# Will this change to a Trainium2 kernel pass its check?

The kernel runs 3 model parts in a row (fnetl, yuan, dsdec) on the 8 cores of one Trainium2 chip. It is written with Tile and Bass and kept as a source tree under src/, which a build step joins into one file. The check builds it, runs it in the instruction-level simulator with the race detector on, and compares the outputs with a reference. The source before the change passes.

## The change

~~~diff
--- a/src/dsdec/loads.py
+++ b/src/dsdec/loads.py
@@ -15,11 +15,9 @@
     return Load(place, kit.arena[place], kit.arena[place][:], kit.ins[name][:, :, :].rearrange("(k p) h e -> p k (h e)", k=KC))
 def first(kit):
     a, ins, out = kit.arena, kit.ins, []
-    for b in (2, 0, 1):
-        out += sequence(kit, b)
-    out += angles(kit) + [latent(kit, "WUK", "dsdec_w_uk"), latent(kit, "WUV", "dsdec_w_uv")]
-    out += layout.load(kit, "WQ3", "dsdec_w_q") + layout.load(kit, "WKV", "dsdec_w_kv")
-    return out + [Load("GCR", a["GCR"], a["GCR"][:, :], ins["dsdec_g_c"][:].unsqueeze(0).to_broadcast([3, 512]))]
+    out += sequence(kit, 2) + sequence(kit, 0) + angles(kit) + [latent(kit, "WUK", "dsdec_w_uk")]
+    out += layout.load(kit, "WQ3", "dsdec_w_q") + layout.load(kit, "WKV", "dsdec_w_kv") + sequence(kit, 1)
+    return out + [latent(kit, "WUV", "dsdec_w_uv"), Load("GCR", a["GCR"], a["GCR"][:, :], ins["dsdec_g_c"][:].unsqueeze(0).to_broadcast([3, 512]))]
 def rest(kit):
     a, ins = kit.arena, kit.ins
     out = layout.paired(layout.load(kit, "WG3", "dsdec_w_gate", 4), layout.load(kit, "WU3", "dsdec_w_up", 4))
--- a/src/fnetl/loads.py
+++ b/src/fnetl/loads.py
@@ -13,6 +13,6 @@
         for place, name in (("CD", "fnetl_cos_d"), ("SD", "fnetl_sin_d")):
             rows = ins[name][:, :].rearrange("(k p) f -> p k f", k=KP)
             out.append(Load(f"{place}{k}", a[place], a[place][:, k : k + 2, :], rows[:, k : k + 2, :]))
-    out += [constants.load_of(kit, "TABF", constants.tables())] + layout.load(kit, "WU1", "fnetl_w_m0up", 2)
+    out += layout.load(kit, "WU1", "fnetl_w_m0up", 2) + [constants.load_of(kit, "TABF", constants.tables())]
     return out + layout.load(kit, "WD1", "fnetl_w_m0down", 2)
 
--- a/src/fnetl/stage_ffn.py
+++ b/src/fnetl/stage_ffn.py
@@ -7,8 +7,7 @@
 GELU, ALU = mybir.ActivationFunctionType.Gelu_apprx_tanh, mybir.AluOpType
 ALL = 8 * HALF
 BIAS_BANK = 7
-EVEN_BANKS, AHEAD = (5, 6, 7, 0, 1, 2, 3, 4), 4
-FIRST_FOLDS = 4
+EVEN_BANKS, AHEAD = (5, 6, 7, 0, 1, 2, 3, 4), 6
 def residual(kit):
     nc, a, dve, pool = kit.nc, kit.arena, kit.dve, kit.pool
     both = a["STAT"][:, 0:KD]
@@ -83,25 +82,26 @@
 def even_up(kit):
     nc, a, pe, act, dve = kit.nc, kit.arena, kit.pe, kit.act, kit.dve
     with kit.section("fnetl_even_up") as s:
-        folds = FoldHalves(kit, ("WK", range(KD)), ("WQ", range(FIRST_FOLDS)))
-        up(kit, EVEN, (4, 5, 6, 7), lambda m: folds.steps(3))
-        kit.stream.feed(until="WV", after=(pe, 3))
+        folds = FoldHalves(kit, ("WK", range(KD)))
+        up(kit, EVEN, (4, 5, 6, 7), lambda m: folds.steps(2))
+        kit.stream.feed(until="WQ", after=(pe, 3))
         nc.scalar.preload_act_table_set(norm.TABLES)
         s.ends_all(pe, act)
         s.last()
         s.ends(pe, *a.get("IN1", "WU1"))
-        s.ends(act, *a.get("H1", "STAT", "WK", "WQ", "FOLD", "YGA"))
-        s.ends(dve, *a.get("YGA", "WK", "WQ", "FOLD"))
-def even_down_ahead(kit):
-    for m in range(0, AHEAD, 2):
+        s.ends(act, *a.get("H1", "STAT", "WK", "FOLD", "YGA"))
+        s.ends(dve, *a.get("YGA", "WK", "FOLD"))
+def even_down_ahead(kit, first, last):
+    for m in range(first, last, 2):
         pair = (m, m + 1)
         down_products(kit, EVEN, pair, [kit.arena.bank(EVEN_BANKS[n], ALL) for n in pair])
 def even_down(kit):
     a, pe, act, dve = kit.arena, kit.pe, kit.act, kit.dve
     with kit.section("fnetl_even_down") as s:
-        folds = FoldHalves(kit, ("WQ", range(FIRST_FOLDS, KD)))
-        down(kit, s, EVEN, EVEN_BANKS, made=AHEAD, meanwhile=lambda m: folds.steps(1))
-        kit.stream.feed(until="UP1:0", after=(pe, 2))
+        folds = FoldHalves(kit, ("WQ", range(KD)))
+        folds.steps(2)
+        down(kit, s, EVEN, EVEN_BANKS, made=AHEAD, meanwhile=lambda m: folds.steps(2))
+        kit.stream.feed(until="UP0:1", after=(pe, 1))
         s.ends_all(pe, act, dve)
         s.last()
         s.ends(pe, *a.get("H1", "WD1"))
--- a/src/fnetl/stage_norm.py
+++ b/src/fnetl/stage_norm.py
@@ -14,10 +14,10 @@
     with kit.section("fnetl_norm") as s:
         full = summed(kit, s, ODD, "SUM0", (0, 1))
         banks, sums = [[a.bank(bank, 4 * HALF)] for bank in (0, 1)], [a.bank(bank, HALF) for bank in (2, 3)]
-        count, rate = norm.centered(kit, full, banks, sums, vec(kit, "fnetl_g_b0"), tokens=HALF, meanwhile=lambda: stage_ffn.even_down_ahead(kit))
+        count, rate = norm.centered(kit, full, banks, sums, vec(kit, "fnetl_g_b0"), tokens=HALF, meanwhile=lambda: stage_ffn.even_down_ahead(kit, 0, 4))
         act.hold(nc.vector, count)
         dve.chain()
-        enter.run(kit, s, a["CV"][:, :, :HALF], rate, a.bank(4, HALF))
+        enter.run(kit, s, a["CV"][:, :, :HALF], rate, a.bank(4, HALF), lambda: stage_ffn.even_down_ahead(kit, 4, stage_ffn.AHEAD))
         s.last()
         s.ends(pe, *a.get("CB", "IDF", "X1R", "VB", "SQ", "SQ2", "ONES_B", "H1", "WD1"))
         s.ends(act, *a.get("VB", "VS", "CV", "SQ", "LNR", "Y0T", "EPS", "SQ2"))
--- a/src/fnetl/stage_rows.py
+++ b/src/fnetl/stage_rows.py
@@ -8,7 +8,7 @@
 def partial(kit):
     nc, a = kit.nc, kit.arena
     with kit.section("fnetl_dft") as s:
-        kit.stream.feed(until="TABF")
+        kit.stream.feed(until="WU1:0")
         rank = nc.scalar.partition_id()
         rows = kit.ins["fnetl_x"][bass.ds(rank // 2 * (2 * ROWS), 2 * ROWS), :].rearrange("(w p) f -> p w f", w=2)
         kit.stream.aside(nc.scalar, [constants.own_masks(kit, rank * 128), Load("XH", a["XH"], a["XH"][:], rows)], 0)
@@ -24,7 +24,7 @@
 def run(kit):
     nc, a, pe, act, dve, pool = kit.nc, kit.arena, kit.pe, kit.act, kit.dve, kit.pool
     with kit.section("fnetl_rows") as s:
-        kit.stream.feed(until="WU1:1", after=(pool, pool.tick(nc.gpsimd.nop())))
+        kit.stream.feed(until="TABF", after=(pool, pool.tick(nc.gpsimd.nop())))
         banks, full = dft.whole_sums(kit, s, lambda: constants.turn_vectors(kit, 5))
         count, rate = norm.centered(kit, full, banks, [a.bank(4, 80), a.bank(7, 80)], vec(kit, "fnetl_g_a0"), tokens=ROWS)
         act.hold(nc.vector, count)
--- a/src/yuan/enter.py
+++ b/src/yuan/enter.py
@@ -9,7 +9,7 @@
     dve.tick(nc.vector.tensor_tensor(cv, cv, norm.over(rate, KZ), MULT))
     dve.chain()
     return [dve.tick(nc.vector.tensor_tensor(out, cv, norm.along(vec(kit, "fnetl_b_b0"), ROWS), ADD)) for out in outs]
-def run(kit, s, cv, rate, total):
+def run(kit, s, cv, rate, total, meanwhile):
     nc, a, pe, act, dve = kit.nc, kit.arena, kit.pe, kit.act, kit.dve
     squares, z = a["SQ2"][:, 0:KZ, :], part_of(a["Y0T"][:], ODD)
     sent, made = scaled(kit, cv, rate, a["ZR"][:], z)
@@ -17,6 +17,7 @@
     dve.hold(nc.scalar, made)
     act.hold(nc.tensor, act.tick(nc.scalar.activation(squares, z, ACTF.Square)))
     pe.hold(nc.scalar, pe.tick(norm.column_sum(kit, total, squares)))
+    meanwhile()
     norm.inverse_rms(kit, total, ROWS, 1024, place=a["LNZ"])
     s.ends(act, a["LNZ"])
 
--- a/src/yuan/loads.py
+++ b/src/yuan/loads.py
@@ -8,7 +8,7 @@
         for c, name in enumerate(("yuan_cos", "yuan_sin"))
     ]
 def plan(kit):
-    out = layout.load(kit, "WK", "yuan_w_k") + layout.load(kit, "WQ", "yuan_w_q") + angles(kit)
+    out = layout.load(kit, "WK", "yuan_w_k") + angles(kit) + layout.load(kit, "WQ", "yuan_w_q")
     return out + layout.load(kit, "WV", "yuan_w_v") + gate_up(kit, 0)[:2] + layout.load(kit, "WO", "yuan_w_o")
 def gate_up(kit, half):
     gate, up = (layout.load(kit, f"{place}{half}", name, 2, 8 * half) for place, name in (("GATE", "yuan_w_gate"), ("UP", "yuan_w_up")))
~~~

## Review

The diff raises AHEAD from 4 to 6 in src/fnetl/stage_ffn.py, moves folds of WQ, and calls even_down_ahead from two places. How do down_products, down and FoldHalves use the banks EVEN_BANKS, the step counts and the waits in this file?

~~~text
$ cat -n src/fnetl/stage_ffn.py | sed -n '1,80p'
1	from concourse import mybir
2	from src.common import constants, evacuate, norm
3	from src.common.constants import vec
4	from src.common.layout import cols
5	from src.fnetl.config import EVEN, HALF, KD, KF, ODD, ROWS, part_of
6	from src.yuan.prepare import FoldHalves
7	GELU, ALU = mybir.ActivationFunctionType.Gelu_apprx_tanh, mybir.AluOpType
8	ALL = 8 * HALF
9	BIAS_BANK = 7
10	EVEN_BANKS, AHEAD = (5, 6, 7, 0, 1, 2, 3, 4), 4
11	FIRST_FOLDS = 4
12	def residual(kit):
13	    nc, a, dve, pool = kit.nc, kit.arena, kit.dve, kit.pool
14	    both = a["STAT"][:, 0:KD]
15	    dve.hold(nc.gpsimd, dve.tick(nc.vector.tensor_tensor(both, vec(kit, "fnetl_b_a0"), vec(kit, "fnetl_b_m0down"), ALU.add)))
16	    for part in (ODD, EVEN):
17	        x, rate = a["X1R"][:, part], part_of(a["LNR"][:, 80 : 80 + ROWS], part)
18	        pool.tick(nc.gpsimd.tensor_tensor(x, part_of(a["CV"][:], part), norm.over(rate, KD), ALU.mult))
19	        pool.chain()
20	        pool.tick(nc.gpsimd.tensor_tensor(x, x, norm.along(both, HALF), ALU.add))
21	def bias_of(kit):
22	    return kit.arena["STAT"][:, KD : KD + KF]
23	def hidden_bias(kit):
24	    nc, a, pe, dve = kit.nc, kit.arena, kit.pe, kit.dve
25	    column, sums = vec(kit, "fnetl_b_a0"), a.bank(BIAS_BANK, KF)
26	    for m in range(KF):
27	        for k in range(KD):
28	            ins = nc.tensor.matmul(sums[:, m : m + 1], a["WU1"][:, k, cols(m)], column[:, k : k + 1], start=k == 0, stop=k == KD - 1)
29	    pe.hold(nc.vector, pe.tick(ins))
30	    return dve.tick(nc.vector.tensor_tensor(bias_of(kit), sums, vec(kit, "fnetl_b_m0up"), ALU.add))
31	def up(kit, part, banks, meanwhile=None):
32	    nc, a, pe, act = kit.nc, kit.arena, kit.pe, kit.act
33	    got, out = a[f"IN{part}"][:].rearrange("p r (k t) -> p r k t", k=KD), a["H1"][:, :, ALL * part : ALL * part + ALL]
34	    filled = []
35	    for m in range(KF):
36	        for k in range(KD):
37	            ins = nc.tensor.matmul(a.bank(banks[m], ALL), a["WU1"][:, k, cols(m)], got[:, :, k, :], start=k == 0, stop=k == KD - 1)
38	            if m == k == 0:
39	                pe.tick(ins)
40	        full = pe.tick(ins)
41	        if meanwhile:
42	            meanwhile(m)
43	        pe.hold(nc.scalar, full)
44	        filled.append(act.tick(nc.scalar.activation(out[:, m, :], a.bank(banks[m], ALL), GELU, bias=bias_of(kit)[:, m : m + 1])))
45	    return filled
46	def down_products(kit, part, blocks, outs, filled=None):
47	    nc, a = kit.nc, kit.arena
48	    hidden = a["H1"][:, :, ALL * part : ALL * part + ALL]
49	    for i, ks in enumerate((range(KF // 2), range(KF // 2, KF))):
50	        done = []
51	        if filled and blocks[0] == 0:
52	            kit.stream.hold(nc.tensor, f"WD1:{i}")
53	        for m, out in zip(blocks, outs):
54	            for k in ks:
55	                if filled and m == 0:
56	                    kit.act.hold(nc.tensor, filled[k])
57	                ins = nc.tensor.matmul(out, a["WD1"][:, k, cols(m)], hidden[:, k, :], start=k == 0, stop=k == KF - 1)
58	            done.append(ins)
59	    return done
60	def down(kit, s, part, banks, filled=None, made=0, meanwhile=None):
61	    def product(blocks, outs):
62	        return down_products(kit, part, blocks, outs, filled)
63	    evacuate.by_receiver(kit, s, KD, banks, product, per_part=KD, tokens=HALF, part=part, made=made, after_pair=meanwhile)
64	def odd(kit):
65	    nc, a, pe, act, dve, pool = kit.nc, kit.arena, kit.pe, kit.act, kit.dve, kit.pool
66	    with kit.section("fnetl_ffn") as s:
67	        residual(kit)
68	        s.ends(pool, a["X1R"])
69	        bias_done = hidden_bias(kit)
70	        constants.cast_tables_rest(kit)
71	        s.ends(dve, *a.get("TABF", "CB"))
72	        nc.scalar.preload_act_table(GELU)
73	        kit.stream.feed(until="CSN", after=(pe, 2))
74	        dve.hold(nc.tensor, bias_done)
75	        filled = up(kit, ODD, (0, 1, 2, 3))
76	        down(kit, s, ODD, (4, 5, 6, 7, 0, 1, 2, 3), filled)
77	        s.ends_all(pe, act, dve)
78	        s.last()
79	        s.ends(pool, *a.get("CV", "STAT", "LNR"))
80	        s.ends(pe, *a.get("IN0", "H1", "WU1", "WD1", "VECB"))
~~~

Those lines show EVEN_BANKS entries 4 and 5 are banks 1 and 2, and made is passed to evacuate.by_receiver; FoldHalves lives in src/yuan/prepare.py. The norm in src/fnetl/stage_norm.py uses banks 0 to 3 too. Where are by_receiver, centered, FoldHalves, feed, hold, bank and enter.run defined and called?

~~~text
$ grep -rnE 'def (by_receiver|centered|column_sum|inverse_rms|feed|hold|bank|aside|load|ends|ends_all|last|steps|even_down|even_up)\b|class |enter\.run|even_down_ahead|FoldHalves\(|EVEN_BANKS' src
src/common/evacuate.py:2:def by_receiver(kit, s, blocks, banks, product, *, per_part, tokens, part=0, made=0, after_pair=None, after_part=None):
src/common/norm.py:8:def column_sum(kit, total, src, *, first=True, last=True):
src/common/norm.py:13:def inverse_rms(kit, total, tokens, width, rows=128, place=None):
src/common/norm.py:20:def centered(kit, full, banks, sums, gain, *, tokens, width=1024, places=("VB", "VS", "CV", "SQ"), rates=None, meanwhile=None):
src/common/section.py:1:class Section:
src/common/section.py:13:    def ends(self, line, *tensors):
src/common/section.py:15:    def ends_all(self, *lines):
src/common/section.py:20:    def last(self):
src/common/kit.py:6:class Kit:
src/common/arena.py:5:class Arena:
src/common/arena.py:30:    def bank(self, i, cols, *, rows=128, at=0, dtype=mybir.dt.float32):
src/common/lines.py:1:class Line:
src/common/lines.py:10:    def hold(self, engine, count=None):
src/common/stream.py:7:class Stream:
src/common/stream.py:22:    def feed(self, size=None, *, until=None, after=None):
src/common/stream.py:31:    def aside(self, engine, loads, lane):
src/common/stream.py:54:    def hold(self, engine, *keys):
src/common/layout.py:4:def load(kit, place, name, pieces=1, first=0):
src/common/exchange.py:7:class Part(NamedTuple):
src/common/exchange.py:28:class Exchange:
src/build.py:43:class Module:
src/build.py:112:            self.edit(n.lineno, line.index(n.name.encode(), line.index(b"class " if isinstance(n, ast.ClassDef) else b"def ", n.col_offset) + 4), n.name, self.prefix + n.name)
src/build.py:158:def load(name):
src/fnetl/stage_ffn.py:10:EVEN_BANKS, AHEAD = (5, 6, 7, 0, 1, 2, 3, 4), 4
src/fnetl/stage_ffn.py:83:def even_up(kit):
src/fnetl/stage_ffn.py:86:        folds = FoldHalves(kit, ("WK", range(KD)), ("WQ", range(FIRST_FOLDS)))
src/fnetl/stage_ffn.py:95:def even_down_ahead(kit):
src/fnetl/stage_ffn.py:98:        down_products(kit, EVEN, pair, [kit.arena.bank(EVEN_BANKS[n], ALL) for n in pair])
src/fnetl/stage_ffn.py:99:def even_down(kit):
src/fnetl/stage_ffn.py:102:        folds = FoldHalves(kit, ("WQ", range(FIRST_FOLDS, KD)))
src/fnetl/stage_ffn.py:103:        down(kit, s, EVEN, EVEN_BANKS, made=AHEAD, meanwhile=lambda m: folds.steps(1))
src/fnetl/stage_norm.py:17:        count, rate = norm.centered(kit, full, banks, sums, vec(kit, "fnetl_g_b0"), tokens=HALF, meanwhile=lambda: stage_ffn.even_down_ahead(kit))
src/fnetl/stage_norm.py:20:        enter.run(kit, s, a["CV"][:, :, :HALF], rate, a.bank(4, HALF))
src/dsdec/stage_queries.py:8:class Queries:
src/yuan/project.py:8:class Projection:
src/yuan/prepare.py:5:class FoldHalves:
src/yuan/prepare.py:8:    def steps(self, count):
src/yuan/attend.py:12:class Head:
src/yuan/attend.py:81:    folds = FoldHalves(kit, ("WV", range(KZ)))
~~~

The grep put by_receiver at src/common/evacuate.py line 2, and enter.run shows one caller, src/fnetl/stage_norm.py line 20, so its new argument breaks no other call. With made=6, how does by_receiver pick pairs, hold PE on bank reuse and call after_pair?

~~~text
$ cat -n src/common/evacuate.py | sed -n '1,40p'
1	from src.common import fold
2	def by_receiver(kit, s, blocks, banks, product, *, per_part, tokens, part=0, made=0, after_pair=None, after_part=None):
3	    nc, a, pe = kit.nc, kit.arena, kit.pe
4	    left = []
5	    for first in range(0, blocks, 2):
6	        pair, outs = (first, first + 1), []
7	        for m in pair:
8	            if m >= len(banks):
9	                line, count = left[m - len(banks)]
10	                line.hold(nc.tensor, count)
11	            outs.append(a.bank(banks[m % len(banks)], 8 * tokens))
12	        full = [pe.tick(ins) for ins in product(pair, outs)] if first >= made else [0, 0]
13	        for m, out, count in zip(pair, outs, full):
14	            line, engine = (kit.dve, nc.vector) if m % 2 else (kit.act, nc.scalar)
15	            copy = nc.vector.tensor_copy if m % 2 else nc.scalar.copy
16	            if count:
17	                pe.hold(engine, count)
18	            to = fold.part_view(kit, part + m // per_part, per_part)
19	            left.append((line, line.tick(copy(to[:, :, m % per_part, :], out.rearrange("p (s t) -> p s t", s=8)))))
20	        if after_pair:
21	            after_pair(first)
22	        if first % per_part == per_part - 2:
23	            whole = part + first // per_part
24	            s.ends(kit.act, a[f"OUT{whole}"])
25	            s.ends(kit.dve, a[f"OUT{whole}"])
26	            if after_part:
27	                after_part(whole)
~~~

The earlier grep put centered at src/common/norm.py line 20, with banks, sums and a meanwhile callback. When does the callback run, which engine reads banks 0 to 3, and does PE hold on those reads before banks 1 and 2 are written by the added pair?

~~~text
$ cat -n src/common/norm.py | sed -n '1,60p'
1	from concourse import mybir
2	ACTF, ALU = mybir.ActivationFunctionType, mybir.AluOpType
3	TABLES = "natural_log_exp_and_others"
4	def over(ap, blocks):
5	    return ap.unsqueeze(1).to_broadcast([ap.shape[0], blocks, ap.shape[1]])
6	def along(ap, tokens):
7	    return ap.unsqueeze(2).to_broadcast([ap.shape[0], ap.shape[1], tokens])
8	def column_sum(kit, total, src, *, first=True, last=True):
9	    blocks = src.shape[1]
10	    for m in range(blocks):
11	        ins = kit.nc.tensor.matmul(total, kit.arena["ONES_B"][:], src[:, m, :], start=first and m == 0, stop=last and m == blocks - 1)
12	    return ins
13	def inverse_rms(kit, total, tokens, width, rows=128, place=None):
14	    nc, act, lnr = kit.nc, kit.act, place or kit.arena["LNR"]
15	    second = lnr.shape[1] // 2
16	    log, rate = lnr[:rows, :tokens], lnr[:rows, second : second + tokens]
17	    act.tick(nc.scalar.activation(log, total, ACTF.Ln, bias=kit.arena["EPS"][:rows], scale=1.0 / width))
18	    act.chain()
19	    return act.tick(nc.scalar.activation(rate, log, ACTF.Exp, scale=-0.5)), rate
20	def centered(kit, full, banks, sums, gain, *, tokens, width=1024, places=("VB", "VS", "CV", "SQ"), rates=None, meanwhile=None):
21	    nc, a, pe, act, dve = kit.nc, kit.arena, kit.pe, kit.act, kit.dve
22	    vb, vs, cv, sq = a.get(*places)
23	    half = lambda t, h: t[:, 4 * h : 4 * h + 4, :tokens]
24	    def out(line, copy, to, h):
25	        step = 4 // len(banks[h])
26	        for i, bank in enumerate(banks[h]):
27	            at = 4 * h + step * i
28	            ins = copy(to[:, at : at + step, :tokens], bank.rearrange("p (m t) -> p m t", m=step))
29	        return line.tick(ins)
30	    pe.hold(nc.scalar, full[0])
31	    low = out(act, nc.scalar.copy, vb, 0)
32	    moved = out(act, nc.scalar.copy, vs, 0)
33	    pe.hold(nc.vector, full[1])
34	    high = out(dve, nc.vector.tensor_copy, vb, 1)
35	    out(dve, nc.vector.tensor_copy, vs, 1)
36	    act.hold(nc.tensor, low)
37	    column_sum(kit, sums[0], half(vb, 0), last=False)
38	    dve.hold(nc.tensor, high)
39	    pe.hold(nc.vector, pe.tick(column_sum(kit, sums[0], half(vb, 1), first=False)))
40	    act.hold(nc.vector, moved)
41	    dve.chain()
42	    for h in range(2):
43	        minus = nc.vector.scalar_tensor_tensor(half(cv, h), over(sums[0], 4), -1.0 / width, half(vs, h), ALU.mult, ALU.add)
44	        dve.hold(nc.scalar, dve.tick(minus))
45	        act.hold(nc.tensor, act.tick(nc.scalar.activation(half(sq, h), half(cv, h), ACTF.Square)))
46	        ins = column_sum(kit, sums[1], half(sq, h), first=h == 0, last=h == 1)
47	    pe.hold(nc.scalar, pe.tick(ins))
48	    if meanwhile:
49	        meanwhile()
50	    for h in range(2):
51	        act.hold(nc.vector, act.n - 1 + h)
52	        dve.tick(nc.vector.tensor_tensor(half(cv, h), half(cv, h), along(gain[:, 4 * h : 4 * h + 4], tokens), ALU.mult))
53	    return inverse_rms(kit, sums[1], tokens, width, place=rates)
~~~

by_receiver sets the count to 0 for made pairs, so lines 16 and 17 of src/common/evacuate.py give no PE wait for blocks 4 and 5 now; in centered, PE is held on ACT and DVE reads. In src/fnetl/stage_norm.py, what follows the callback of enter.run, and which waits remain for the added pair?

~~~text
$ cat -n src/fnetl/stage_norm.py | sed -n '1,40p'
1	from concourse import mybir
2	from src.common import fold, norm
3	from src.common.constants import vec
4	from src.fnetl import stage_ffn
5	from src.fnetl.config import EVEN, HALF, KD, ODD, ROWS, part_of
6	from src.yuan import enter
7	HALVES = (slice(0, 4 * HALF), slice(4 * HALF, 8 * HALF))
8	def summed(kit, s, part, place, banks):
9	    for h, bank in enumerate(banks):
10	        fold.start(kit, bank, kit.arena["X1R"][:, part, 4 * h : 4 * h + 4, :].rearrange("p m t -> p (m t)"))
11	    return [fold.receive(kit, s, place, bank, cols=HALVES[h], last=h == 1) for h, bank in enumerate(banks)]
12	def run(kit):
13	    nc, a, pe, act, dve = kit.nc, kit.arena, kit.pe, kit.act, kit.dve
14	    with kit.section("fnetl_norm") as s:
15	        full = summed(kit, s, ODD, "SUM0", (0, 1))
16	        banks, sums = [[a.bank(bank, 4 * HALF)] for bank in (0, 1)], [a.bank(bank, HALF) for bank in (2, 3)]
17	        count, rate = norm.centered(kit, full, banks, sums, vec(kit, "fnetl_g_b0"), tokens=HALF, meanwhile=lambda: stage_ffn.even_down_ahead(kit))
18	        act.hold(nc.vector, count)
19	        dve.chain()
20	        enter.run(kit, s, a["CV"][:, :, :HALF], rate, a.bank(4, HALF))
21	        s.last()
22	        s.ends(pe, *a.get("CB", "IDF", "X1R", "VB", "SQ", "SQ2", "ONES_B", "H1", "WD1"))
23	        s.ends(act, *a.get("VB", "VS", "CV", "SQ", "LNR", "Y0T", "EPS", "SQ2"))
24	        s.ends(dve, *a.get("VB", "VS", "CV", "LNR", "Y0T", "VECB"))
25	        s.ends_all(pe, act, dve)
26	def even(kit):
27	    nc, a, pe, act, dve = kit.nc, kit.arena, kit.pe, kit.act, kit.dve
28	    with kit.section("fnetl_norm_even") as s:
29	        full = summed(kit, s, EVEN, "SUME", (4, 5))
30	        banks, sums = [[a.bank(bank, 4 * HALF)] for bank in (4, 5)], [a.bank(bank, HALF) for bank in (6, 7)]
31	        norm.centered(kit, full, banks, sums, vec(kit, "fnetl_g_b0"), tokens=HALF, places=("VBE", "VSE", "CVE", "SQE"), rates=a["LNZ"])
32	        s.last()
33	        s.ends(pe, *a.get("CB", "IDF", "X1R", "VBE", "SQE", "ONES_B"))
34	        s.ends(act, *a.get("VBE", "VSE", "CVE", "SQE", "LNZ", "EPS"))
35	        s.ends(dve, *a.get("VBE", "VSE", "CVE", "VECB"))
36	        s.ends_all(pe, act, dve)
37	def even_scaled(kit):
38	    a, dve = kit.arena, kit.dve
39	    with kit.section("fnetl_even_scaled") as s:
40	        enter.scaled(kit, a["CVE"][:], a["LNZ"][:, HALF : 2 * HALF], part_of(a["Y0T"][:], EVEN))
~~~

The diff changes until keys of feed and, in even_down, the count in after, and the grep put feed at src/common/stream.py line 22. How do feed, hold and aside choose queues, order loads, place tiles and block, given the reordered plans?

~~~text
$ cat -n src/common/stream.py | sed -n '1,75p'
1	from collections import namedtuple
2	RING = 7
3	Load = namedtuple("Load", "key target dst src")
4	Ticket = namedtuple("Ticket", "section sem value")
5	def kilobytes(load):
6	    return load.dst.free_nbytes() / 1024
7	class Stream:
8	    def __init__(self, tc):
9	        self.nc = tc.nc
10	        self.sems = [tc.alloc_semaphore(f"stream_{i}") for i in range(RING)]
11	        self.counts = [0] * RING
12	        self.turn = 0
13	        self.section = None
14	        self.group = []
15	        self.pending, self.tickets = [], {}
16	        self.sides = [tc.alloc_semaphore(f"stream_side{i}") for i in range(2)]
17	    def enter(self, section):
18	        self.section, self.counts = section, [0] * RING
19	    def plan(self, *lists):
20	        for loads in lists:
21	            self.pending += loads
22	    def feed(self, size=None, *, until=None, after=None):
23	        if after:
24	            after[0].hold(self.nc.sync, after[1])
25	        if until:
26	            size = sum(map(kilobytes, self.pending[: 1 + max(i for i, x in enumerate(self.pending) if x.key == until)]))
27	        while self.pending and size >= kilobytes(self.pending[0]) - 0.01:
28	            load = self.pending.pop(0)
29	            size -= kilobytes(load)
30	            self.start(load)
31	    def aside(self, engine, loads, lane):
32	        for load in loads:
33	            engine.dma_start(load.dst, load.src).then_inc(self.sides[lane], 16)
34	        for load in loads:
35	            self.section.at(self.sides[lane], 16 * len(loads), (load.target,))
36	            self.tickets[load.key] = [Ticket(self.section, self.sides[lane], 16 * len(loads))]
37	    def start(self, load):
38	        engine = self.nc.sync
39	        if self.group and self.group[-1].key != load.key:
40	            self.close()
41	        i = self.turn % RING
42	        if not self.group and self.counts[i]:
43	            engine.wait_ge(self.sems[i], self.counts[i])
44	        engine.dma_start(load.dst, load.src).then_inc(self.sems[i], 16)
45	        self.counts[i] += 16
46	        self.group.append(load)
47	    def close(self):
48	        if self.group:
49	            i = self.turn % RING
50	            self.section.at(self.sems[i], self.counts[i], {id(load.target): load.target for load in self.group}.values())
51	            self.tickets.setdefault(self.group[0].key, []).append(Ticket(self.section, self.sems[i], self.counts[i]))
52	            self.group = []
53	            self.turn += 1
54	    def hold(self, engine, *keys):
55	        self.close()
56	        for ticket in (t for key in keys for t in self.tickets[key]):
57	            if ticket.section is self.section:
58	                engine.wait_ge(ticket.sem, ticket.value)
~~~

The order of stages between even_up, the norm and even_down decides which PE wait covers the made banks, and the lists given to the stream's plan decide load order. Where are the stages called, and where are stream.feed, stream.hold and stream.aside used across src?

~~~text
$ grep -rnE 'stage_[a-z]+\.[a-z_]+\(|stream\.(feed|hold|aside)|kit\.section\(|\.(even_up|even_down|run|odd|partial|plan|first|rest)\(kit' src
src/schedule.py:23:        fnetl_loads.plan(kit), yuan_loads.plan(kit), yuan_loads.gate_up(kit, 0)[2:], yuan_loads.gate_up(kit, 1),
src/schedule.py:24:        yuan_loads.down(kit), dsdec_loads.first(kit), dsdec_loads.rest(kit),
src/schedule.py:39:    stage_rows.partial(kit)
src/schedule.py:41:    stage_rows.run(kit)
src/schedule.py:43:    stage_ffn.odd(kit)
src/schedule.py:46:        stage_ffn.even_up(kit)
src/schedule.py:48:        stage_norm.run(kit)
src/schedule.py:50:        stage_ffn.even_down(kit)
src/schedule.py:55:        stage_attention.run(kit)
src/schedule.py:57:        stage_norm.even(kit)
src/schedule.py:58:        yuan_norm.run(kit)
src/schedule.py:60:        stage_norm.even_scaled(kit)
src/schedule.py:61:        stage_norm.rows(kit, 3)
src/schedule.py:63:        yuan_ffn.first(kit)
src/schedule.py:67:    yuan_ffn.run(kit)
src/schedule.py:73:    stage_cache.run(kit)
src/schedule.py:74:    stage_queries.first(kit)
src/schedule.py:75:    stage_queries.run(kit)
src/schedule.py:77:    stage_attend.run(kit)
src/schedule.py:80:    stage_out.run(kit)
src/schedule.py:86:        stage_finish.run(kit)
src/schedule.py:89:        dsdec_ffn.run(kit)
src/schedule.py:91:    dsdec_finish.run(kit)
src/common/constants.py:41:    kit.stream.aside(engine, loads, 1)
src/common/constants.py:52:    kit.stream.hold(nc.vector, "MASKS")
src/common/constants.py:60:    kit.stream.hold(nc.tensor, "VECR")
src/fnetl/stage_rows.py:10:    with kit.section("fnetl_dft") as s:
src/fnetl/stage_rows.py:11:        kit.stream.feed(until="TABF")
src/fnetl/stage_rows.py:14:        kit.stream.aside(nc.scalar, [constants.own_masks(kit, rank * 128), Load("XH", a["XH"], a["XH"][:], rows)], 0)
src/fnetl/stage_rows.py:26:    with kit.section("fnetl_rows") as s:
src/fnetl/stage_rows.py:27:        kit.stream.feed(until="WU1:1", after=(pool, pool.tick(nc.gpsimd.nop())))
src/fnetl/stage_ffn.py:52:            kit.stream.hold(nc.tensor, f"WD1:{i}")
src/fnetl/stage_ffn.py:66:    with kit.section("fnetl_ffn") as s:
src/fnetl/stage_ffn.py:73:        kit.stream.feed(until="CSN", after=(pe, 2))
src/fnetl/stage_ffn.py:85:    with kit.section("fnetl_even_up") as s:
src/fnetl/stage_ffn.py:88:        kit.stream.feed(until="WV", after=(pe, 3))
src/fnetl/stage_ffn.py:101:    with kit.section("fnetl_even_down") as s:
src/fnetl/stage_ffn.py:104:        kit.stream.feed(until="UP1:0", after=(pe, 2))
src/fnetl/dft.py:12:    kit.stream.hold(nc.tensor, "CT")
src/fnetl/dft.py:27:    nc, a, pe, act, dve, hold = kit.nc, kit.arena, kit.pe, kit.act, kit.dve, kit.stream.hold
(67 lines in all)
~~~

stage_norm.py line 20 and the diff put the added pair after the PE tick that ACT waits on, so its order against the copies rests on the section end; feed pops loads in order and hold skips tickets of other sections. What do ends, ends_all, last and section exit do about PE, ACT and DVE?

~~~text
$ cat -n src/common/section.py | sed -n '1,60p'
1	class Section:
2	    def __init__(self, kit, name):
3	        self.kit, self.done = kit, {}
4	        self.guard = kit.tc.tile_critical(name=name, done=self.done)
5	    def __enter__(self):
6	        for line in self.kit.lines:
7	            line.n = 0
8	        self.kit.arena.touched.clear()
9	        self.kit.arena.used.clear()
10	        self.kit.stream.enter(self)
11	        self.guard.__enter__()
12	        return self
13	    def ends(self, line, *tensors):
14	        self.at(line.sem, line.n, tensors)
15	    def ends_all(self, *lines):
16	        for line in lines:
17	            self.ends(line, *(self.kit.arena.banks[i] for i in sorted(self.kit.arena.touched)))
18	    def at(self, sem, value, tensors):
19	        self.done.setdefault((sem, value), []).extend(t[:] for t in tensors)
20	    def last(self):
21	        for line in self.kit.lines:
22	            if line.n:
23	                line.chain()
24	                line.tick(line.engine.nop())
25	                self.at(line.sem, line.n, ())
26	    def __exit__(self, *exc):
27	        self.kit.stream.close()
28	        listed = {t.name for tensors in self.done.values() for t in tensors}
29	        missing = {name for name in self.kit.arena.used if self.kit.arena.placed[name].name not in listed}
30	        assert exc[0] or not missing, f"done= leaves out {sorted(missing)}: the section would drain"
31	        for line in self.kit.lines:
32	            assert exc[0] or not line.n or (line.sem, line.n) in self.done, "last() is missing"
33	        return self.guard.__exit__(*exc)
~~~

last adds a chain and a ticked nop on each line that has ticked, and the done map ties banks 1 and 2 to that PE count. Pair 4 and 5 ends in matmuls with no tick, followed on PE by that nop. Do the libraries order a nop's increment after earlier matmuls of its engine?

~~~text
$ grep -rnE '\bnop\b.*(order|complet|retire|drain|wait|before|after|earlier)|(in.order|retire|complet)[a-z]*.*\b(engine|PE|matmul|instruction)s?\b.*(order|earlier|before|previous|prior|semaphore|increment)' docs
(library or docs, not printed)
~~~

The docs grep pointed to memories/02-psum.md lines 210 to 214: matmuls finish in program order (with a reserve on different tiles), but, unless strict ordering is forced, a sequencer nop's increment waits for the dispatch of earlier instructions, not their completion. From the earlier grep of src/schedule.py lines 48 and 50, what runs between the norm and even_down that could give ACT and DVE another wait on PE?

~~~text
$ cat -n src/schedule.py | sed -n '14,73p'
14	from src.yuan import stage_ffn as yuan_ffn
15	from src.yuan import stage_norm as yuan_norm
16	def spec():
17	    return {**fnetl_config.SPEC, **yuan_config.SPEC, **dsdec_config.SPEC}
18	def flat(t):
19	    return t[:].rearrange("p m t -> p (m t)")
20	def run(tc, ins, outs):
21	    kit = Kit(tc, ins, outs)
22	    kit.stream.plan(
23	        fnetl_loads.plan(kit), yuan_loads.plan(kit), yuan_loads.gate_up(kit, 0)[2:], yuan_loads.gate_up(kit, 1),
24	        yuan_loads.down(kit), dsdec_loads.first(kit), dsdec_loads.rest(kit),
25	    )
26	    fnetl(kit)
27	    yuan(kit)
28	    dsdec(kit)
29	    assert not kit.stream.pending, kit.stream.pending[0].key
30	def halves(kit, name):
31	    return (gather(flat(kit.arena[f"{name}{part}"]), kit.arena[f"IN{part}"][:]) for part in range(2))
32	def scatter_parts(kit):
33	    return (scatter(kit.arena[f"OUT{part}"][:], kit.arena[f"SUM{part}"][:]) for part in range(2))
34	def store(kit, engine, out, rows):
35	    for _ in kit.exchange.on_root([engine.engine]):
36	        engine.dma_start(out, rows)
37	def fnetl(kit):
38	    a, exchange = kit.arena, kit.exchange
39	    stage_rows.partial(kit)
40	    exchange.send(to_partner(lambda rank: a["PS"][:, 1 - rank % 2], a["PX"][:]))
41	    stage_rows.run(kit)
42	    exchange.send(*halves(kit, "X1B"))
43	    stage_ffn.odd(kit)
44	    with exchange.over(*a.get("SUM0", "GZ", "RATEZ", "SUME")):
45	        exchange.send(scatter(a["OUT0"][:], a["SUM0"][:]))
46	        stage_ffn.even_up(kit)
47	        prepare.turn_angles(kit, (2, 3))
48	        stage_norm.run(kit)
49	        exchange.send(gather(flat(a["ZR"]), a["GZ"][:]), gather(a["LNZ"][:, 40:80], a["RATEZ"][:]))
50	        stage_ffn.even_down(kit)
51	        exchange.send(scatter(a["OUT1"][:], a["SUME"][:]))
52	def yuan(kit):
53	    a, exchange, send = kit.arena, kit.exchange, kit.exchange.send
54	    with exchange.over(*a.get("SUM0", "SUM1", "IN0", "IN1", "RATE")):
55	        stage_attention.run(kit)
56	        send(*scatter_parts(kit))
57	        stage_norm.even(kit)
58	        yuan_norm.run(kit)
59	        exchange.start(*halves(kit, "H2T"), gather(a["LNR"][:, 80:120], a["RATE"][:]))
60	        stage_norm.even_scaled(kit)
61	        stage_norm.rows(kit, 3)
62	        exchange.arrive(1, block=True)
63	        yuan_ffn.first(kit)
64	        exchange.arrive()
65	    send(to_root(a["Y0R"][:80, :], a["Y0G"][:], lambda r: a["Y0G"][:, r, :]))
66	    store(kit, kit.nc.gpsimd, kit.outs[0][:, :].rearrange("(r p) f -> p r f", r=8), a["Y0G"][:])
67	    yuan_ffn.run(kit)
68	    last_rows = [gather(flat(a[f"P24{part}"]), a[f"GX{part}"][:]) for part in range(2)]
69	    rows = [scatter(a[f"OUT{part}"][:], a[f"IN{part}"][:]) for part in range(2)]
70	    send(*(x for pair in zip(last_rows, rows) for x in pair))
71	def dsdec(kit):
72	    nc, a, send = kit.nc, kit.arena, kit.exchange.send
73	    stage_cache.run(kit)
~~~

The section end uses Line.chain and Line.tick, and the stream's reordered keys need their readers. How do chain and tick count in src/common/lines.py terms, where are TABF, CSN, WQ, UP0 and UP1 held or fed, and what do other PE callbacks tick?

~~~text
$ grep -rnE 'TABF|CSN|feed\(|"UP|UP0|UP1|"W[QKV]"|def (chain|tick)|self\.n\b|wait_ge|WUV|"TABLES|meanwhile\(\)' src
src/common/norm.py:49:        meanwhile()
src/common/lines.py:5:        self.n = 0
src/common/lines.py:6:    def tick(self, instruction):
src/common/lines.py:8:        self.n += 1
src/common/lines.py:9:        return self.n
src/common/lines.py:11:        engine.wait_ge(self.sem, self.n if count is None else count)
src/common/lines.py:12:    def chain(self):
src/common/lines.py:13:        self.engine.wait_ge(self.sem, self.n)
src/common/stream.py:22:    def feed(self, size=None, *, until=None, after=None):
src/common/stream.py:43:            engine.wait_ge(self.sems[i], self.counts[i])
src/common/stream.py:58:                engine.wait_ge(ticket.sem, ticket.value)
src/common/constants.py:67:    kit.dve.tick(kit.nc.vector.tensor_copy(kit.arena["CB"][:, 128:WIDTH], kit.arena["TABF"][:]))
src/common/plan.py:50:    "TABF": ("C", 8768, (128, 316), f32),
src/common/plan.py:52:    "CSN": ("C", 11584, (80, 2, 4, 64), bf),
src/common/plan.py:78:    "UP0": ("A", 11008, (128, 8, 688), bf),
src/common/plan.py:80:    "UP1": ("A", 33024, (128, 8, 688), bf),
src/common/plan.py:81:    "WQ": ("B", 0, (128, 16, 256), bf),
src/common/plan.py:82:    "WK": ("B", 8192, (128, 16, 256), bf),
src/common/plan.py:83:    "WV": ("B", 16384, (128, 16, 256), bf),
src/common/plan.py:130:    "WUV": ("H", 2048, (128, 4, 256), bf),
src/fnetl/stage_rows.py:11:        kit.stream.feed(until="TABF")
src/fnetl/stage_rows.py:27:        kit.stream.feed(until="WU1:1", after=(pool, pool.tick(nc.gpsimd.nop())))
src/fnetl/stage_ffn.py:71:        s.ends(dve, *a.get("TABF", "CB"))
src/fnetl/stage_ffn.py:73:        kit.stream.feed(until="CSN", after=(pe, 2))
src/fnetl/stage_ffn.py:86:        folds = FoldHalves(kit, ("WK", range(KD)), ("WQ", range(FIRST_FOLDS)))
src/fnetl/stage_ffn.py:88:        kit.stream.feed(until="WV", after=(pe, 3))
src/fnetl/stage_ffn.py:93:        s.ends(act, *a.get("H1", "STAT", "WK", "WQ", "FOLD", "YGA"))
src/fnetl/stage_ffn.py:94:        s.ends(dve, *a.get("YGA", "WK", "WQ", "FOLD"))
src/fnetl/stage_ffn.py:102:        folds = FoldHalves(kit, ("WQ", range(FIRST_FOLDS, KD)))
src/fnetl/stage_ffn.py:104:        kit.stream.feed(until="UP1:0", after=(pe, 2))
src/fnetl/stage_ffn.py:108:        s.ends(act, *a.get("WQ", "FOLD", "YGA"))
src/fnetl/stage_ffn.py:109:        s.ends(dve, *a.get("YGA", "WQ", "FOLD"))
src/fnetl/dft.py:81:    meanwhile()
src/fnetl/loads.py:16:    out += [constants.load_of(kit, "TABF", constants.tables())] + layout.load(kit, "WU1", "fnetl_w_m0up", 2)
src/dsdec/stage_out.py:20:                w = a["WUV"][:, k, 128 * head : 128 * head + 128]
src/dsdec/stage_out.py:35:        s.ends(pe, *a.get("CB", "GC", "GCT", "WUV", "WO3", "MX3"))
src/dsdec/stage_cache.py:22:            kit.stream.feed(**fed, after=(pe, pe.n))
src/dsdec/stage_attend.py:96:        kit.stream.feed(until="WD3", after=(kit.pool, kit.pool.tick(nc.gpsimd.nop())))
src/dsdec/loads.py:20:    out += angles(kit) + [latent(kit, "WUK", "dsdec_w_uk"), latent(kit, "WUV", "dsdec_w_uv")]
src/yuan/project.py:5:ORDER = (("WK", 0), ("WQ", 0), ("WK", 1), ("WQ", 1))
(62 lines in all)
~~~

src/schedule.py lines 48 to 50 put an exchange.send alone between stage_norm.run and even_down; lines.py lines 12 and 13 show chain waits only for counted ticks, though other callbacks' ticks were not shown. Does FoldHalves touch PE, and which yuan feeds and holds follow the shortened feed to UP0:1?

~~~text
$ grep -rnE 'stream\.|feed\(|FOLD|class FoldHalves|def steps|kit\.pe\b|YGA' src/yuan
src/yuan/project.py:24:        self.full.append(self.kit.pe.tick(ins))
src/yuan/project.py:32:        kit.pe.hold(nc.vector, self.full[j])
src/yuan/project.py:41:        kit.pe.hold(nc.scalar, kit.pe.tick(ins))
src/yuan/project.py:53:        self.turns.append(kit.pe.tick(ins))
src/yuan/project.py:57:        kit.pe.hold(line.engine, self.turns[j])
src/yuan/project.py:66:        self.values_full.append(kit.pe.tick(ins))
src/yuan/project.py:69:        kit.pe.hold(line.engine, self.values_full[i])
src/yuan/stage_ffn.py:25:    pe = kit.pe
src/yuan/stage_ffn.py:36:    nc, a, pe, act, dve = kit.nc, kit.arena, kit.pe, kit.act, kit.dve
src/yuan/stage_ffn.py:39:        kit.stream.feed(until="GCR")
src/yuan/stage_ffn.py:42:        kit.stream.hold(nc.tensor, "GATE1:1", "UP1:1")
src/yuan/stage_ffn.py:62:        kit.stream.feed(until="WU3:0", after=(pe, full))
src/yuan/stage_ffn.py:83:        kit.stream.hold(nc.tensor, "WDN")
src/yuan/stage_attention.py:6:    nc, a, pe, act, dve = kit.nc, kit.arena, kit.pe, kit.act, kit.dve
src/yuan/stage_attention.py:21:        s.ends(act, *a.get("QK", "V", "P", "PTT", "MIX", "STAT", "WV", "FOLD", "YGA"))
src/yuan/stage_attention.py:22:        s.ends(dve, *a.get("AB0", "AB1", "COS2", "SIN2", "RATEZ", "CRS", "QK", "V", "P", "PTT", "STAT", "WV", "FOLD", "YGA"))
src/yuan/enter.py:13:    nc, a, pe, act, dve = kit.nc, kit.arena, kit.pe, kit.act, kit.dve
src/yuan/stage_finish.py:6:    nc, a, pe, act, dve = kit.nc, kit.arena, kit.pe, kit.act, kit.dve
src/yuan/prepare.py:5:class FoldHalves:
src/yuan/prepare.py:8:    def steps(self, count):
src/yuan/prepare.py:12:            w, high = kit.arena[place], kit.arena["FOLD"][:, n % RING, :]
src/yuan/prepare.py:14:                kit.stream.hold(nc.scalar, place)
src/yuan/prepare.py:17:            low, high_gain = (kit.arena["YGA"][:, at : at + 1] for at in (k, k + KZ))
src/yuan/prepare.py:21:    nc, a, pe, dve = kit.nc, kit.arena, kit.pe, kit.dve
src/yuan/stage_norm.py:7:    nc, a, pe, act, dve = kit.nc, kit.arena, kit.pe, kit.act, kit.dve
src/yuan/attend.py:29:            self.scored.append(kit.pe.tick(ins))
src/yuan/attend.py:33:            kit.pe.hold(nc.vector, self.scored[i])
src/yuan/attend.py:63:        return kit.pe.tick(ins)
src/yuan/attend.py:68:        kit.pe.hold(engine, full)
src/yuan/attend.py:77:        return self.kit.pe.tick(ins)
src/yuan/attend.py:79:    nc, a, pe, act, dve = kit.nc, kit.arena, kit.pe, kit.act, kit.dve
~~~

The last grep answers both: the printed prepare.py lines show no PE tick in FoldHalves, and src/yuan/stage_ffn.py lines 39 and 42 feed until GCR and hold GATE1:1 and UP1:1, with no earlier feed in src/yuan. Two unordered accesses stand. Does the check report a data race on the made PSUM banks or on the first pieces of GATE1 and UP1?

## Verdict

1. The change makes AHEAD 6, puts blocks 4 and 5 (banks 1 and 2) after the column sum in enter.run, reorders loads, and ends even_down's feed at UP0:1 instead of UP1:0.
2. Overwriting banks 1 and 2: centered (src/common/norm.py, 34, 35 and 43) reads them on DVE; the second sum, which inverse_rms reads on ACT, lies in bank 3; bank 2 is guarded through later DVE and ACT waits. Likely closed.
3. Copies of blocks 4 and 5: evacuate.py lines 12, 16 and 17 give made blocks no PE hold. Before, all made products preceded the ticked column sum. Now no ticked matmul follows blocks 4 and 5 before their copies; section.py lines 20 to 25 add a chain, which waits for old ticks, and a nop, whose increment does not mark matmul completion according to the documentation. schedule.py lines 48 to 50 show a send alone between. Likely fires.
4. Loads: src/yuan/stage_ffn.py line 39 now likely starts GATE1:0 and UP1:0 in its own section, while line 42 holds PE on GATE1:1 and UP1:1. Formerly UP1:0 came in an earlier section. stream.py lines 56 to 58 wait for the named keys where line 42 stands, and that leaves the first pieces unordered against any matmul that reads them before line 42. Likely fires too.
5. Open: the readers of TABF, the dsdec load order and the placement of the moved loads were not traced. Both decisive risks lead to a data race.

Forecast: data race.

## The check

~~~text
tile_stack_fnetl_yuan_dsdec.py: 39 modules, 2051 lines
E   concourse.bass_interp.WorkerRaceCondition: Worker process crashed during simulation: 1 (exit code 1), 2 (exit code 1), 3 (exit code 1), 4 (exit code 1), 5 (exit code 1), 6 (exit code 1), 7 (exit code 1), 8 (exit code 1)
E   Worker 1 raised bass_rust.PsumBankConflict: PSUM bank conflict (core 0): Activation READ(bank1) and the earlier PE WRITE(bank1) both use PSUM bank 1, partitions 0-31, and nothing orders them: the earlier instruction is PE instruction #343 and engine Activation is only synchronized with PE instructions through #337. Two engines may not access one 2048-byte PSUM bank within the same 32-partition quadrant at the same time, reads included and whether or not their bytes overlap (here partitions 0-127 on PE and 0-127 on Activation): the bank is one single-ported RAM per partition and the hardware does not arbitrate. On trn2 the NEFF runs to completion and NRT reports TRAINIUM_NC_ERROR_TYPE_PSUM_COLLISION (NRT_EXEC_COMPLETED_WITH_ERR, code 1004), a colliding read can return corrupted data and a colliding Activation or DVE write is mostly dropped; measured for every pairing of a PE write, an Activation read or write and a DVE read or write in one block, clean across quadrants and across banks. Order the two with a semaphore wait, or put them on different banks. (neuron-cc's scheduler fen
E   Prior Instruction I-1121 :  PE Matmult out=[dt.float32@bank1_set:[[512, 128], [1, 320]]] in=[dt.bfloat16@timed_kernel/H1_773_set+2240:[[2560, 128], [1, 320]], dt.bfloat16@timed_kernel/WD1_100_set+3584:[[4096, 128], [1, 128]]] start_tensor_calc=False stop_tensor_calc=True tile_size=(128, 128) tile_position=(0, 0)  layer=timed_kernel
E   Current Instruction I-1173 : ACT TensorCopy out=[dt.bfloat16@timed_kernel/OUT1_1154_set+160:[[2560, 128], [320, 8], [1, 40]]] in=[dt.float32@bank1_set:[[512, 128], [1, 320]]]  update:S[line_act]++1 layer=timed_kernel
E   Prior WRITE AP: PhysicalAccessPattern(ap=[[512, 128], [1, 320]], offset=0, dtype=dt.float32, dynamic_ap_info=None, memref='bank1', memsetref='bank1_set', shape_register=None, bass_ap=None)
E   Current READ AP: PhysicalAccessPattern(ap=[[512, 128], [1, 320]], offset=0, dtype=dt.float32, dynamic_ap_info=None, memref='bank1', memsetref='bank1_set', shape_register=None, bass_ap=None)
E   Prior Instruction Traceback:
E     File "test_sim_stack_fnetl_yuan_dsdec.py", line 1161, in test_tile_stack_fnetl_yuan_dsdec
E       _rtest()
E     File "test_sim_stack_fnetl_yuan_dsdec.py", line 867, in test_tile_stack_fnetl_yuan_dsdec
E       _ret = tile_stack_fnetl_yuan_dsdec_kernel(tc, ins, outs)
E     File "src/main.py:5, in tile_stack_fnetl_yuan_dsdec_kernel
E       schedule__run(tc, ins, outs)
E     File "src/schedule.py:26, in schedule__run
E       schedule__fnetl(kit)
E     File "src/schedule.py:48, in schedule__fnetl
E       fnetl_stage_norm__run(kit)
E     File "src/fnetl/stage_norm.py:20, in fnetl_stage_norm__run
E       yuan_enter__run(kit, s, a["CV"][:, :, :fnetl_config__HALF], rate, a.bank(4, fnetl_config__HALF), lambda: fnetl_stage_ffn__even_down_ahead(kit, 4, fnetl_stage_ffn__AHEAD))
E     File "src/yuan/enter.py:20, in yuan_enter__run
E       meanwhile()
E     File "src/fnetl/stage_norm.py:20, in <lambda>
E       yuan_enter__run(kit, s, a["CV"][:, :, :fnetl_config__HALF], rate, a.bank(4, fnetl_config__HALF), lambda: fnetl_stage_ffn__even_down_ahead(kit, 4, fnetl_stage_ffn__AHEAD))
E     File "src/fnetl/stage_ffn.py:97, in fnetl_stage_ffn__even_down_ahead
E       fnetl_stage_ffn__down_products(kit, fnetl_config__EVEN, pair, [kit.arena.bank(fnetl_stage_ffn__EVEN_BANKS[n], fnetl_stage_ffn__ALL) for n in pair])
E     File "src/fnetl/stage_ffn.py:56, in fnetl_stage_ffn__down_products
E       ins = nc.tensor.matmul(out, a["WD1"][:, k, common_layout__cols(m)], hidden[:, k, :], start=k == 0, stop=k == fnetl_config__KF - 1)
E   Current Instruction Traceback:
E     File "test_sim_stack_fnetl_yuan_dsdec.py", line 1161, in test_tile_stack_fnetl_yuan_dsdec
E       _rtest()
E     File "test_sim_stack_fnetl_yuan_dsdec.py", line 867, in test_tile_stack_fnetl_yuan_dsdec
E       _ret = tile_stack_fnetl_yuan_dsdec_kernel(tc, ins, outs)
E     File "src/main.py:5, in tile_stack_fnetl_yuan_dsdec_kernel
E       schedule__run(tc, ins, outs)
E     File "src/schedule.py:26, in schedule__run
E       schedule__fnetl(kit)
E     File "src/schedule.py:50, in schedule__fnetl
E       fnetl_stage_ffn__even_down(kit)
E     File "src/fnetl/stage_ffn.py:103, in fnetl_stage_ffn__even_down
E       fnetl_stage_ffn__down(kit, s, fnetl_config__EVEN, fnetl_stage_ffn__EVEN_BANKS, made=fnetl_stage_ffn__AHEAD, meanwhile=lambda m: folds.steps(2))
...
E       common_evacuate__by_receiver(kit, s, fnetl_config__KD, banks, product, per_part=fnetl_config__KD, tokens=fnetl_config__HALF, part=part, made=made, after_pair=meanwhile)
E     File "src/common/evacuate.py:19, in common_evacuate__by_receiver
E       left.append((line, line.tick(copy(to[:, :, m % per_part, :], out.rearrange("p (s t) -> p s t", s=8)))))
E   (The other workers' errors are in this exception's `raised`, and on stderr.)
1 failed
~~~

## Finding the cause

The check raised PsumBankConflict: ACT read bank 1 while synchronized with PE only through #337, not the made matmul #343. The second suspicion is unsettled. In src/yuan/stage_ffn.py, which feeds and holds cover the first pieces of GATE1 and UP1 now that even_down stops at UP0:1?

~~~text
$ cat -n src/yuan/stage_ffn.py | sed -n '1,70p'
1	from concourse import mybir
2	from src.common import evacuate, norm
3	from src.common.layout import cols
4	from src.yuan.config import FT, KD, LATE, ROWS, T
5	SILU, MULT = mybir.ActivationFunctionType.Silu, mybir.AluOpType.mult
6	BANKS = ((0, 1), (2, 3), (4, 5), (6, 7))
7	SHORT = FT[-1][1]
8	def outputs(kit, m):
9	    count, up_from = FT[m][1], 64 if FT[m][1] <= 64 else 0
10	    gate, up = (kit.arena.bank(bank, T) for bank in BANKS[m % 4])
11	    return gate[:count, :], up[up_from : up_from + count, :]
12	def products(kit, m, *quarters):
13	    a, (first, count), per = kit.arena, FT[m], KD // 4
14	    for quarter in quarters:
15	        half, at = quarter // 2, per * (quarter % 2)
16	        got = a[f"IN{half}"][:].rearrange("p r (k t) -> p r k t", k=KD // 2)
17	        for k in range(at, at + per):
18	            for out, name in zip(outputs(kit, m), ("GATE", "UP")):
19	                ins = kit.nc.tensor.matmul(
20	                    out, a[f"{name}{half}"][:, k, first : first + count], got[:, :, k, :],
21	                    start=quarter == 0 and k == 0, stop=quarter == 3 and k == at + per - 1,
22	                )
23	    return ins
24	def first(kit):
25	    pe = kit.pe
26	    with kit.section("yuan_ffn_first") as s:
27	        kit.pool.hold(kit.nc.sync, kit.pool.tick(kit.nc.gpsimd.nop()))
28	        for m in range(4):
29	            ins = products(kit, m, 0, 1)
30	        pe.hold(kit.nc.gpsimd, pe.tick(ins))
31	        kit.pool.tick(kit.nc.gpsimd.nop())
32	        s.last()
33	        s.ends(pe, *kit.arena.get("IN0", "GATE0", "UP0"))
34	        s.ends_all(pe)
35	def run(kit):
36	    nc, a, pe, act, dve = kit.nc, kit.arena, kit.pe, kit.act, kit.dve
37	    with kit.section("yuan_ffn") as s:
38	        made = []
39	        kit.stream.feed(until="GCR")
40	        for m in range(4):
41	            products(kit, m, 2)
42	        kit.stream.hold(nc.tensor, "GATE1:1", "UP1:1")
43	        for m, (_, count) in enumerate(FT):
44	            if m >= 4:
45	                dve.hold(nc.tensor, made[m - 4])
46	                products(kit, m, 0, 1, 2)
47	            full = pe.tick(products(kit, m, 3))
48	            (gate, up), scaled, gated = outputs(kit, m), a["GT"][:count, m % 2], a["SG"][:count, m % 2, :]
49	            pe.hold(nc.vector, full)
50	            rate = a["RATE"][:count].rearrange("p r t -> p (r t)")
51	            over = dve.tick(nc.vector.tensor_tensor(scaled[:, 0, :], gate, rate, MULT))
52	            dve.tick(nc.vector.tensor_tensor(scaled[:, 1, :], up, rate, MULT))
53	            dve.hold(nc.scalar, over)
54	            act.hold(nc.vector, act.tick(nc.scalar.activation(gated, scaled[:, 0, :], SILU)))
55	            dve.chain()
56	            if m == len(FT) - 1:
57	                nc.vector.tensor_tensor(a["HID"][64 : 64 + count, m, :], gated, scaled[:, 1, :], MULT)
58	            made.append(dve.tick(nc.vector.tensor_tensor(a["HID"][:count, m, :], gated, scaled[:, 1, :], MULT)))
59	        s.ends(act, a["GT"])
60	        s.ends(dve, *a.get("GT", "RATE"))
61	        s.ends(pe, *a.get("IN0", "IN1", "GATE0", "UP0", "GATE1", "UP1"))
62	        kit.stream.feed(until="WU3:0", after=(pe, full))
63	        nc.scalar.preload_act_table_set(norm.TABLES)
64	        def product(blocks, outs):
65	            for m, out in zip(blocks, outs):
66	                for k in range(len(FT) - 1):
67	                    if m == 0:
68	                        dve.hold(nc.tensor, made[k])
69	                    nc.tensor.matmul(out, a["WDN"][:, k, cols(m)], a["HID"][:, k, :], start=k == 0, stop=False)
70	            if blocks[0] == 0:
~~~

The feed in even_down ends at UP0:1, so the order of pending pieces matters. Does src/yuan/loads.py list GATE1:0 and UP1:0 before GATE1:1 and UP1:1, so that the next feed starts them?

~~~text
$ cat -n src/yuan/loads.py | sed -n '1,30p'
1	from src.common import layout
2	from src.common.stream import Load
3	from src.yuan.config import HID
4	def angles(kit):
5	    csn = kit.arena["CSN"]
6	    return [
7	        Load("CSN", csn, csn[:, c], kit.ins[name][:, :].rearrange("(i p) e -> p i e", i=4))
8	        for c, name in enumerate(("yuan_cos", "yuan_sin"))
9	    ]
10	def plan(kit):
11	    out = layout.load(kit, "WK", "yuan_w_k") + angles(kit) + layout.load(kit, "WQ", "yuan_w_q")
12	    return out + layout.load(kit, "WV", "yuan_w_v") + gate_up(kit, 0)[:2] + layout.load(kit, "WO", "yuan_w_o")
13	def gate_up(kit, half):
14	    gate, up = (layout.load(kit, f"{place}{half}", name, 2, 8 * half) for place, name in (("GATE", "yuan_w_gate"), ("UP", "yuan_w_up")))
15	    return layout.paired(gate, up)
16	def down(kit):
17	    wd, src = kit.arena["WDN"], kit.ins["yuan_w_down"]
18	    out = [Load("WDN", wd, wd[:, k, :], src[128 * k : 128 * k + 128, :]) for k in range(5)]
19	    return out + [Load("WDN", wd, wd[at : at + HID - 640, 5, :], src[640:HID, :]) for at in (0, 64)]
~~~

The changed even_down_ahead now has two callers. Which of its lines returns or ticks the last matmul, and does any count in even_down depend on the PE ticks of the norm section?

~~~text
$ cat -n src/fnetl/stage_ffn.py | sed -n '80,112p'
80	        s.ends(act, *a.get("H1", "STAT"))
81	        s.ends(dve, *a.get("STAT", "VECB"))
82	def even_up(kit):
83	    nc, a, pe, act, dve = kit.nc, kit.arena, kit.pe, kit.act, kit.dve
84	    with kit.section("fnetl_even_up") as s:
85	        folds = FoldHalves(kit, ("WK", range(KD)))
86	        up(kit, EVEN, (4, 5, 6, 7), lambda m: folds.steps(2))
87	        kit.stream.feed(until="WQ", after=(pe, 3))
88	        nc.scalar.preload_act_table_set(norm.TABLES)
89	        s.ends_all(pe, act)
90	        s.last()
91	        s.ends(pe, *a.get("IN1", "WU1"))
92	        s.ends(act, *a.get("H1", "STAT", "WK", "FOLD", "YGA"))
93	        s.ends(dve, *a.get("YGA", "WK", "FOLD"))
94	def even_down_ahead(kit, first, last):
95	    for m in range(first, last, 2):
96	        pair = (m, m + 1)
97	        down_products(kit, EVEN, pair, [kit.arena.bank(EVEN_BANKS[n], ALL) for n in pair])
98	def even_down(kit):
99	    a, pe, act, dve = kit.arena, kit.pe, kit.act, kit.dve
100	    with kit.section("fnetl_even_down") as s:
101	        folds = FoldHalves(kit, ("WQ", range(KD)))
102	        folds.steps(2)
103	        down(kit, s, EVEN, EVEN_BANKS, made=AHEAD, meanwhile=lambda m: folds.steps(2))
104	        kit.stream.feed(until="UP0:1", after=(pe, 1))
105	        s.ends_all(pe, act, dve)
106	        s.last()
107	        s.ends(pe, *a.get("H1", "WD1"))
108	        s.ends(act, *a.get("WQ", "FOLD", "YGA"))
109	        s.ends(dve, *a.get("YGA", "WQ", "FOLD"))
~~~

The repair would add a PE tick between centered and the section end. In src/common/lines.py, how does tick attach the increment, and does anything there limit a tick on a matmul?

~~~text
$ cat -n src/common/lines.py | sed -n '1,20p'
1	class Line:
2	    def __init__(self, tc, engine, name):
3	        self.engine = engine
4	        self.sem = tc.alloc_semaphore(f"line_{name}")
5	        self.n = 0
6	    def tick(self, instruction):
7	        instruction.then_inc(self.sem, 1)
8	        self.n += 1
9	        return self.n
10	    def hold(self, engine, count=None):
11	        engine.wait_ge(self.sem, self.n if count is None else count)
12	    def chain(self):
13	        self.engine.wait_ge(self.sem, self.n)
~~~

Line.tick attaches one increment, and yuan_ffn line 41 multiplies with the first half of GATE1 and UP1 before the hold of line 42; loads.py lines 13 to 15 pair the pieces, in an order not printed. Does any feed between even_down and yuan_ffn.run load GATE1:0 and UP1:0 in an earlier section?

~~~text
$ grep -rnE 'feed\(|feed=|\.feed|def paired|return \[.*zip' src
src/common/stream.py:22:    def feed(self, size=None, *, until=None, after=None):
src/common/layout.py:13:def paired(first, second):
src/common/layout.py:14:    return [one for pair in zip(first, second) for one in pair]
src/fnetl/stage_rows.py:11:        kit.stream.feed(until="WU1:0")
src/fnetl/stage_rows.py:27:        kit.stream.feed(until="TABF", after=(pool, pool.tick(nc.gpsimd.nop())))
src/fnetl/stage_ffn.py:72:        kit.stream.feed(until="CSN", after=(pe, 2))
src/fnetl/stage_ffn.py:87:        kit.stream.feed(until="WQ", after=(pe, 3))
src/fnetl/stage_ffn.py:104:        kit.stream.feed(until="UP0:1", after=(pe, 1))
src/dsdec/stage_cache.py:22:            kit.stream.feed(**fed, after=(pe, pe.n))
src/dsdec/stage_attend.py:96:        kit.stream.feed(until="WD3", after=(kit.pool, kit.pool.tick(nc.gpsimd.nop())))
src/yuan/stage_ffn.py:39:        kit.stream.feed(until="GCR")
src/yuan/stage_ffn.py:62:        kit.stream.feed(until="WU3:0", after=(pe, full))
~~~

The order of paired pieces and the keys that load gives decide which keys a hold may name. How do load and paired in src/common/layout.py build their keys and order?

~~~text
$ grep -rnE . src/common/layout.py
1:from src.common.stream import Load
2:def cols(block):
3:    return slice(128 * block, 128 * block + 128)
4:def load(kit, place, name, pieces=1, first=0):
5:    a, src = kit.arena[place], kit.ins[name]
6:    blocks = a.shape[1]
7:    whole, step = src[:, :].rearrange("(k p) f -> p k f", p=128), blocks // pieces
8:    keys = [f"{place}:{i}" for i in range(pieces)] if pieces > 1 else [place]
9:    return [
10:        Load(key, a, a[:, i : i + step, :], whole[:, first + i : first + i + step, :])
11:        for key, i in zip(keys, range(0, blocks, step))
12:    ]
13:def paired(first, second):
14:    return [one for pair in zip(first, second) for one in pair]
~~~

No feed line lies between even_down and yuan_ffn.run, and layout.py lines 13 and 14 interleave the pieces as GATE1:0, UP1:0, GATE1:1, UP1:1, so the first pieces now start in yuan_ffn without a hold. Does the kernel pass with a counted last matmul and with a hold on those pieces?

The message names ACT's copy of bank 1 in evacuate.by_receiver against PE matmul #343 from even_down_ahead, with ACT synchronized through PE #337. The added pair is issued at src/yuan/enter.py line 20, after the column sum's tick, and line 97 of src/fnetl/stage_ffn.py ticks nothing. Section.last then waits for old ticks and counts a nop, which does not mark completion of those matmuls; by_receiver adds no hold for made blocks. The change to AHEAD and the new callback set it off. Separately, the feed shortened to UP0:1 leaves GATE1:0 and UP1:0 to line 39 of src/yuan/stage_ffn.py, where line 41 reads them before the hold of line 42, which names the second pieces alone.

~~~diff
--- a/src/fnetl/stage_ffn.py
+++ b/src/fnetl/stage_ffn.py
@@ -94,7 +94,8 @@
 def even_down_ahead(kit, first, last):
     for m in range(first, last, 2):
         pair = (m, m + 1)
-        down_products(kit, EVEN, pair, [kit.arena.bank(EVEN_BANKS[n], ALL) for n in pair])
+        done = down_products(kit, EVEN, pair, [kit.arena.bank(EVEN_BANKS[n], ALL) for n in pair])
+    kit.pe.tick(done[-1])
 def even_down(kit):
     a, pe, act, dve = kit.arena, kit.pe, kit.act, kit.dve
     with kit.section("fnetl_even_down") as s:
--- a/src/yuan/stage_ffn.py
+++ b/src/yuan/stage_ffn.py
@@ -37,6 +37,7 @@
     with kit.section("yuan_ffn") as s:
         made = []
         kit.stream.feed(until="GCR")
+        kit.stream.hold(nc.tensor, "GATE1:0", "UP1:0")
         for m in range(4):
             products(kit, m, 2)
         kit.stream.hold(nc.tensor, "GATE1:1", "UP1:1")
~~~

The chain in Section.last now waits for the last made matmul, so the copies of banks 1 and 2 are ordered, and PE waits for the first pieces of GATE1 and UP1. The check likely passes; the reordered dsdec loads remain the least examined part.

~~~text
tile_stack_fnetl_yuan_dsdec.py: 39 modules, 2053 lines
Relative error of output 0 in the simulator: 3.311e-03
Relative error of output 1 in the simulator: 6.543e-03
Relative error of output 2 in the simulator: 7.509e-03
1 passed
~~~

The fix was run again with one part left out at a time (lines of the changed kernel):
- src/fnetl/stage_ffn.py:97: needed; without it: E   concourse.bass_interp.WorkerRaceCondition: Worker process crashed during simulation: 1 (exit code 1), 2 (exit code 1), 3 (exit code 1), 4 (exit code 1), 5 (exit code 1), 6 (exit code 1), 7 (exit c
- src/yuan/stage_ffn.py:40: needed; without it: E   concourse.bass_interp.WorkerRaceCondition: Worker process crashed during simulation: 2 (exit code 1), 3 (exit code 1), 4 (exit code 1), 5 (exit code 1), 6 (exit code 1), 7 (exit code 1), 8 (exit c

## Why

The changed even_down_ahead writes blocks 4 and 5 into banks 1 and 2 after the column sum's tick in src/yuan/enter.py, uncounted. Section.last's chain covers counted ticks, its nop did not order the matmuls, and by_receiver gives made blocks no PE hold; so ACT read bank 1 synchronized with PE through #337, not #343, and the check raised PsumBankConflict. Separately, ending even_down's feed at UP0:1 leaves GATE1:0 and UP1:0 to yuan_ffn, whose hold named the second pieces. Counting the last made matmul and holding the first pieces passed; leaving out either part brought a WorkerRaceCondition. Those cut-off messages name no tile and do not separate GATE1:0 from UP1:0. In these runs, made products held where a counted PE matmul, their own last or a later one, preceded Section.last's nop, and failed where that nop alone followed them.

Read before the verdict: src/fnetl/stage_ffn.py:1-80, src/common/evacuate.py:1-40, src/common/norm.py:1-60, src/fnetl/stage_norm.py:1-40, src/common/stream.py:1-75, src/common/section.py:1-60, src/schedule.py:14-73.
